# Will this change to a Trainium2 kernel pass its check?

The kernel runs 3 model parts in a row (bertb, ebf, cerebras) on the 8 cores of one Trainium2 chip. It is written with Tile and Bass and kept as a source tree under src/, which a build step joins into one file. The check builds it, runs it in the instruction-level simulator with the race detector on, and compares the outputs with a reference. The source before the change passes.

## The change

~~~diff
--- a/src/bertb/attend.py
+++ b/src/bertb/attend.py
@@ -1,6 +1,7 @@
 from src.bertb import project
-from src.bertb.config import SEG0, T
+from src.bertb.config import LOC, SEG0, T
 from src.bertb.project import windows
+from src.common import exchange
 from src.common.types import ACT, ALU, AX
 CHUNKS = (("a", 0, 256), ("a", 256, 512), ("a", 768, 512), ("b", 256, 480), ("b", 0, 256))
 N_KEY = T // 128
@@ -30,9 +31,9 @@
     nc, att = k.nc, k.s.att
     m, g = units(c)[u][1], unit0(c) + u
     nc.vector.wait_ge(att["mx"], 2 * g + 2)
-    if g >= 4:
-        nc.vector.wait_ge(att["rw"], g - 3)
-    nc.vector.tensor_reduce(k.t["nm"][0:m, g % 4 : g % 4 + 1], k.t["pm"][0:m, 2 * g % 8 : 2 * g % 8 + 2], AX.X, ALU.max, negate=True).then_inc(att["nm"], 1)
+    if g >= 8:
+        nc.vector.wait_ge(att["rw"], g - 7)
+    nc.vector.tensor_reduce(k.t["nm"][0:m, g % 8 : g % 8 + 1], k.t["pm"][0:m, 2 * g % 8 : 2 * g % 8 + 2], AX.X, ALU.max, negate=True).then_inc(att["nm"], 1)
 def turn(k, c, u):
     nc, att = k.nc, k.s.att
     m, g = units(c)[u][1], unit0(c) + u
@@ -40,7 +41,7 @@
     if u == 0 and c >= 2:
         nc.tensor.wait_ge(att["mv"], c - 1)
     row = k.arena.bank(mix_bank(c), 1, m, 128 * u, row0=64)
-    nc.tensor.matmul(row, k.t["nm"][0:m, g % 4 : g % 4 + 1], k.t["ident"][0:m, 0:m], start=True, stop=True).then_inc(att["rw"], 1)
+    nc.tensor.matmul(row, k.t["nm"][0:m, g % 8 : g % 8 + 1], k.t["ident"][0:m, 0:m], start=True, stop=True).then_inc(att["rw"], 1)
 def row_copy(k, c):
     head, q0, nq = CHUNKS[c]
     k.nc.scalar.wait_ge(k.s.att["rw"], unit0(c + 1))
@@ -101,11 +102,16 @@
             by = lambda ap: ap.rearrange("p (g r q) -> p g r q", g=3, r=8)
         op = nc.vector.tensor_tensor(out, by(num), by(t["kept"][:, half, 0:nq]), ALU.mult)
     op.then_inc(att["mv"], 1)
+HALVES = [(c, u, half) for c in range(len(CHUNKS)) for u in range(len(units(c))) for half in range(2)]
+EARLY = 8
+def step(j):
+    return (j - EARLY) * 27 // 20 if j < 28 else 2 * j - 28
 def ahead(c, i):
-    u = len(units(c))
-    if i < 8:
-        return [(score, c, j // 2, j % 2) for j in range(2 * u) if 8 * j // (2 * u) == i]
-    return [(turn, c, j) for j in range(u) if (j == u - 1) == (i == 9)]
+    out = [(score, *HALVES[j]) for j in range(EARLY, len(HALVES)) if step(j) == N_KEY * c + i]
+    if i >= 8 and c + 1 < len(CHUNKS):
+        u = len(units(c + 1))
+        out += [(turn, c + 1, j) for j in range(u) if (j == u - 1) == (i == 9)]
+    return out
 def run(k, item):
     item[0](k, *item[1:])
     if item[0] is score and item[3] == 1:
@@ -119,14 +125,15 @@
     nc.scalar.wait_ge(s.pe, n.pe)
     nc.vector.wait_ge(s.pe, n.pe)
     nc.vector.memset(k.t["mixa"][:, T:], 0.0)
-    for u in range(2):
-        run(k, (score, 0, u, 0))
-        run(k, (score, 0, u, 1))
-        project.values(k, n, u)
+    for c in range(3):
+        for half in HALVES[2 * c : 2 * c + 2]:
+            run(k, (score, *half))
+        project.values(k, n, c)
     turn(k, 0, 0)
     turn(k, 0, 1)
     row_copy(k, 0)
-    project.values(k, n, 2)
+    for half in HALVES[6:EARLY]:
+        run(k, (score, *half))
     nc.tensor.wait_ge(s.act, n.act + 3)
     n = n._replace(pe=n.pe + 3, act=n.act + 3)
     for c in range(len(CHUNKS)):
@@ -137,7 +144,7 @@
             if i == 1 and c:
                 inverse(k, n, c - 1)
                 mix(k, n, c - 1)
-            for item in ahead(c + 1, i) if c + 1 < len(CHUNKS) else ():
+            for item in ahead(c, i):
                 run(k, item)
             product(k, c, i)
             if i + 2 < N_KEY:
@@ -147,7 +154,7 @@
     inverse(k, n, c)
     mix(k, n, c)
     return n._replace(act=n.act + 2 * len(CHUNKS), dve=n.dve + 4)
-def windows_of_a(k, n):
+def send_a(k, n):
     nc, s, t = k.nc, k.s, k.t
     nc.gpsimd.wait_ge(s.att["mv"], 3)
     nc.gpsimd.wait_ge(s.pool, n.pool)
@@ -155,5 +162,13 @@
     nc.gpsimd.tensor_copy(send[:, :, 0:64], t["mixa"][:, 0:SEG0].rearrange("p (r q) -> p r q", r=8)).then_inc(s.pool, 1)
     segs = windows(t["mixa"], SEG0 - 4, 40).rearrange("p (g r) q -> p g r q", g=3)
     nc.gpsimd.tensor_copy(send[:, :, 64:].rearrange("p r (g q) -> p g r q", g=3), segs).then_inc(s.pool, 1)
+    nc.gpsimd.wait_ge(s.pool, n.pool + 2)
+    scatter(k, slice(0, 64), "mix0a")
     return n._replace(pool=n.pool + 2)
+def send_b(k):
+    k.nc.gpsimd.wait_ge(k.s.att["mv"], len(CHUNKS))
+    scatter(k, slice(64, 128), "mix0b")
+def scatter(k, rows, sem):
+    t = k.t
+    exchange.scatter(k, t["recv"][rows, :, 0:LOC], t["send"][rows].rearrange("p r q -> p (r q)"), sem, "R p (S f) -> S p R f")
 
--- a/src/bertb/config.py
+++ b/src/bertb/config.py
@@ -10,6 +10,7 @@
 SEG0 = 512
 LOC = 64 + SEGS * WIN
 TILES = ((0, 64), (64, 120))
+WIDE = 64 + 128
 HALF = LOC // 2
 EPS = 1e-5
 
--- a/src/bertb/ffn.py
+++ b/src/bertb/ffn.py
@@ -1,11 +1,16 @@
-from src.bertb.config import D, EPS, LOC, TILES
+from src.bertb.config import D, EPS, LOC, TILES, WIDE
 from src.bertb.plan import B_DOWN, B_O
 from src.common import norm, stream, transpose
 from src.common.types import ACT, ALU
 from src.common.vec import column
 ORDER = (1, 0)
+COLS = {0: slice(0, 64), 1: slice(64, WIDE)}
 def pair(k, bank, m):
     return k.arena.bank(bank, m, 1024).rearrange("p (b x) -> p b x", b=2)[:, :, 0:384]
+def pads(k, n):
+    for name in ("recv", "x1T", "hidT"):
+        k.nc.gpsimd.memset(k.t[name][:, :, LOC:], 0.0).then_inc(k.s.pool, 1)
+    return n._replace(pool=n.pool + 3)
 def halves(ap):
     return ap.rearrange("p (b x) -> p b x", b=2)
 def project(k, n):
@@ -15,20 +20,22 @@
     nc.tensor.wait_ge(s.first["rows0"], 32)
     nc.tensor.wait_ge(s.att["mx"], 2 * 16)
     for i in ORDER:
-        m = TILES[i][1]
+        m = (64, 128)[i]
         for b in range(2):
             ps = pair(k, 2 * i, m)[:, b]
-            nc.tensor.matmul(ps, t["ident"][0:m, 0:m], t["own"][0:m, i, 384 * b : 384 * b + 384], start=True, stop=False)
+            nc.tensor.matmul(ps, t["ident"][0 : TILES[i][1], 0:m], t["own"][0 : TILES[i][1], i, 384 * b : 384 * b + 384], start=True, stop=False)
             nc.tensor.matmul(ps, t["ones"][0:1, 0:m], t["rows0"][0:1, B_O + 384 * b : B_O + 384 * b + 384], start=False, stop=False)
     for w in wo:
         stream.arrived(nc.tensor, s, w)
-    nc.tensor.wait_ge(s.rx["mix0"], 16)
+    nc.tensor.wait_ge(s.rx["mix0a"], 16)
+    nc.tensor.wait_ge(s.rx["mix0b"], 16)
+    nc.tensor.wait_ge(s.pool, n.pool)
     for i in ORDER:
-        first, m = TILES[i]
+        m = (64, 128)[i]
         for r in range(8):
             for b in range(2):
                 op = nc.tensor.matmul(
-                    pair(k, 2 * i, m)[:, b], t["recv"][:, r, first : first + m], wo[r % 2].tensor[:, r // 2, 384 * b : 384 * b + 384], start=False, stop=r == 7
+                    pair(k, 2 * i, m)[:, b], t["recv"][:, r, COLS[i]], wo[r % 2].tensor[:, r // 2, 384 * b : 384 * b + 384], start=False, stop=r == 7
                 )
         op.then_inc(s.pe, 1)
     return n._replace(pe=n.pe + 2)
@@ -66,21 +73,21 @@
             nc.tensor.wait_ge(s.act, n.act + h - 3)
         ps = k.arena.bank(h % 4, 128, LOC)
         for c in range(6):
-            op = nc.tensor.matmul(ps, w.tensor[:, c, 128 * (h % 6) : 128 * (h % 6) + 128], t["x1T"][:, c, :], start=c == 0, stop=c == 5)
+            op = nc.tensor.matmul(ps, w.tensor[:, c, 128 * (h % 6) : 128 * (h % 6) + 128], t["x1T"][:, c, 0:LOC], start=c == 0, stop=c == 5)
         op.then_inc(s.pe, 1)
         nc.scalar.wait_ge(s.pe, n.pe + h + 1)
         bias = t["vec"][:, column("bertb_b_up") + h : column("bertb_b_up") + h + 1]
-        nc.scalar.activation(out=t["hidT"][:, h, :], in_=ps, func=ACT.Gelu_apprx_tanh, bias=bias).then_inc(s.act, 1)
+        nc.scalar.activation(out=t["hidT"][:, h, 0:LOC], in_=ps, func=ACT.Gelu_apprx_tanh, bias=bias).then_inc(s.act, 1)
     return n._replace(pe=n.pe + 24, act=n.act + 24)
 def down(k, n):
     nc, s, t = k.nc, k.s, k.t
     for i in ORDER:
-        first, m = TILES[i]
+        m = (64, 128)[i]
         for b in range(2):
             ps = pair(k, 4 + 2 * i, m)[:, b]
             nc.tensor.matmul(ps, t["ones"][0:1, 0:m], t["rows0"][0:1, B_DOWN + 384 * b : B_DOWN + 384 * b + 384], start=True, stop=False)
             for c in range(3):
-                x1 = t["x1T"][:, 3 * b + c, first : first + m]
+                x1 = t["x1T"][:, 3 * b + c, COLS[i]]
                 nc.tensor.matmul(ps[:, 128 * c : 128 * c + 128], x1, t["ident"][:], start=False, stop=False)
     for h in range(24):
         w = k.u[f"bertb_down{h // 6}"]
@@ -88,10 +95,10 @@
             stream.arrived(nc.tensor, s, w)
         nc.tensor.wait_ge(s.act, n.act + h + 1)
         for i in ORDER:
-            first, m = TILES[i]
+            m = (64, 128)[i]
             for b in range(2):
                 op = nc.tensor.matmul(
-                    pair(k, 4 + 2 * i, m)[:, b], t["hidT"][:, h, first : first + m], w.tensor[:, h % 6, 384 * b : 384 * b + 384], start=False, stop=h == 23
+                    pair(k, 4 + 2 * i, m)[:, b], t["hidT"][:, h, COLS[i]], w.tensor[:, h % 6, 384 * b : 384 * b + 384], start=False, stop=h == 23
                 )
             if h == 23 or (h % 6 == 5 and i == ORDER[1]):
                 op.then_inc(s.pe, 1)
--- a/src/bertb/plan.py
+++ b/src/bertb/plan.py
@@ -1,5 +1,5 @@
 from concourse import bass
-from src.bertb.config import D, HALF, LOC, T
+from src.bertb.config import D, HALF, LOC, T, WIDE
 from src.common import arena as A
 from src.common.stream import Unit, by_chunks
 from src.common.types import BF16, F32
@@ -15,8 +15,8 @@
         ("qbn", [64, PAD], BF16, 50016),
         ("qb", [128, 8 * HALF], BF16, 52608),
         ("vab", [128, 10, 2, 128], BF16, 54080),
-        ("recv", [128, 8, LOC], BF16, 59200),
-        ("rows0", [1, 2112], BF16, 62144),
+        ("recv", [128, 8, WIDE], BF16, 59200),
+        ("rows0", [1, 2112], BF16, 62272),
         ("own", [120, 2, D], BF16, 67136),
         ("gm_bm", [120, 2, D], BF16, 70208),
         ("pm", [128, 8], F32, 73280),
@@ -32,9 +32,9 @@
     ]
     ffn = [
         ("zhat", [120, 2, D], BF16, 15360),
-        ("x1T", [128, 6, LOC], BF16, 18432),
-        ("hidT", [128, 24, LOC], BF16, 20640),
-        ("tmp", [120, 2, D], F32, 29472),
+        ("x1T", [128, 6, WIDE], BF16, 18432),
+        ("hidT", [128, 24, WIDE], BF16, 20736),
+        ("tmp", [120, 2, D], F32, 29952),
     ]
     return A.table(arena, A.WORK, A.END, first + over_xs + ffn)
 PE_PROJECT, PE_VEC, PE_ATTEND, PE_OUT, PE_NORM, PE_UP, PE_DOWN, PE_END = 0, 16, 19, 22, 24, 28, 52, 57
--- a/src/common/sems.py
+++ b/src/common/sems.py
@@ -13,7 +13,7 @@
     sent: object
     done: object
 ATT = ("sc", "mx", "nm", "rw", "rc", "st", "ex", "av", "mv")
-RX = ("mix0", "key0", "key1", "val0", "val1", "hand", "seg2", "mix2a", "mix2b", "row2a", "row2b", "sum2a", "sum2b", "out0", "out1", "out2a", "out2b")
+RX = ("mix0a", "mix0b", "key0", "key1", "val0", "val1", "hand", "seg2", "mix2a", "mix2b", "row2a", "row2b", "sum2a", "sum2b", "out0", "out1", "out2a", "out2b")
 FIRST = ("pid", "wk", "wq", "wv", "x0", "x1", "x2", "x3", "x4", "vec", "row", "rows0", "xpad", "own", "bcast", "pbpad", "row1", "row2", "vec2", "xs2", "ebf_bias0", "ebf_bias1")
 def alloc(tc):
     new = tc.alloc_semaphore
--- a/src/schedule.py
+++ b/src/schedule.py
@@ -55,10 +55,9 @@
     n = vec.transpose(nc, s, n, k.arena, t["vec_rows"], t["ident"], t["vec"], 0)
     n = taps.gate(k, n)
     n = attend.emit(k, n)
-    n = attend.windows_of_a(k, n)
-    nc.gpsimd.wait_ge(s.att["mv"], len(attend.CHUNKS))
-    nc.gpsimd.wait_ge(s.pool, n.pool)
-    exchange.scatter(k, t["recv"][:], t["send"][:].rearrange("p r q -> p (r q)"), "mix0", "R p (S f) -> S p R f")
+    n = attend.send_a(k, n)
+    attend.send_b(k)
+    n = ffn.pads(k, n)
     n = taps.merge(k, n)
     n = ffn.project(k, n)
     nc.sync.wait_ge(s.pe, n.pe)
@@ -110,7 +109,7 @@
         cer_output.send(k, n, i)
     for i in range(2):
         exchange.collect(k, "out2" + "ab"[i], 1)
-    exchange.leave(k, 13, output.SENDS + ebf_output.SENDS + 2)
+    exchange.leave(k, 14, output.SENDS + ebf_output.SENDS + 2)
 def store(tc, outs, dram, t):
     nc = tc.nc
     with tc.If(nc.partition_id() == 0):
~~~

## Review

The diff widens recv, x1T and hidT to WIDE columns and moves rows0 to 62272, all in src/bertb/plan.py. Which tiles lie beside these in that table, and do the new byte ranges run into a neighbour?

~~~text
$ cat -n src/bertb/plan.py | sed -n '1,70p'
1	from concourse import bass
2	from src.bertb.config import D, HALF, LOC, T
3	from src.common import arena as A
4	from src.common.stream import Unit, by_chunks
5	from src.common.types import BF16, F32
6	PAD = T + 8
7	def tensors(arena):
8	    first = [
9	        ("xs", [128, 10, D], BF16, 0),
10	        ("xT", [128, 6, PAD], BF16, 15360),
11	        ("wkqv", [128, 3, 6, 192], BF16, 30816),
12	        ("ka", [128, T], BF16, 42336),
13	        ("kb", [128, T], BF16, 44896),
14	        ("qa", [128, T], BF16, 47456),
15	        ("qbn", [64, PAD], BF16, 50016),
16	        ("qb", [128, 8 * HALF], BF16, 52608),
17	        ("vab", [128, 10, 2, 128], BF16, 54080),
18	        ("recv", [128, 8, LOC], BF16, 59200),
19	        ("rows0", [1, 2112], BF16, 62144),
20	        ("own", [120, 2, D], BF16, 67136),
21	        ("gm_bm", [120, 2, D], BF16, 70208),
22	        ("pm", [128, 8], F32, 73280),
23	        ("nm", [128, 16], BF16, 73312),
24	        ("y0", [120, 2, D], BF16, 73568),
25	    ]
26	    over_xs = [
27	        ("pt", [128, 4, 512], BF16, 0),
28	        ("mixa", [64, PAD], BF16, 4096),
29	        ("send", [128, 8, LOC], BF16, 6688),
30	        ("rinv", [64, 512], F32, 9632),
31	        ("kept", [64, 2, 480], F32, 11680),
32	    ]
33	    ffn = [
34	        ("zhat", [120, 2, D], BF16, 15360),
35	        ("x1T", [128, 6, LOC], BF16, 18432),
36	        ("hidT", [128, 24, LOC], BF16, 20640),
37	        ("tmp", [120, 2, D], F32, 29472),
38	    ]
39	    return A.table(arena, A.WORK, A.END, first + over_xs + ffn)
40	PE_PROJECT, PE_VEC, PE_ATTEND, PE_OUT, PE_NORM, PE_UP, PE_DOWN, PE_END = 0, 16, 19, 22, 24, 28, 52, 57
41	ATT = {"sc": 32, "mx": 32, "nm": 16, "rw": 16, "rc": 5, "st": 50, "ex": 50, "av": 50, "mv": 5}
42	B_KQV, B_O, B_DOWN = 0, 576, 1344
43	def units(ins):
44	    wo, up, down = ins["bertb_w_o"], ins["bertb_w_up"], ins["bertb_w_down"]
45	    lo, hi = slice(0, 64), slice(64, 128)
46	    out = []
47	    for h in range(2):
48	        a = bass.AP(wo, 128 * h * D, [[D, 64], [192 * D, 4], [1, D]])
49	        b = bass.AP(wo, 64 * D, [[D, 64], [192 * D, 4], [1, D]])
50	        out.append(Unit(f"bertb_wo{h}", [128, 4, D], [(lo, a), (hi, b)], PE_NORM))
51	    for b in range(4):
52	        src = up[:, 768 * b : 768 * b + 768].rearrange("(k p) n -> p k n", p=128)
53	        out.append(Unit(f"bertb_up{b}", [128, 6, 768], by_chunks(src, 3), PE_UP + 6 * b + 6))
54	    for b in range(4):
55	        src = down[768 * b : 768 * b + 768, :].rearrange("(k p) n -> p k n", p=128)
56	        out.append(Unit(f"bertb_down{b}", [128, 6, D], by_chunks(src, 3), PE_DOWN + b + 1 + b // 3))
57	    return out
~~~

The table shows recv at 59200 taking 8*192*2=3072 bytes, so 62272; x1T ends 20736, hidT 29952, and neighbours start there, but other tables were not shown. The diff splits one scatter into two through exchange: how are semaphores done there?

~~~text
$ cat -n src/common/exchange.py | sed -n '1,75p'
1	from concourse import replica_groups as groups
2	N_CORE = 8
3	ARRIVED = 16
4	def scatter(k, out, in_, sem, pattern):
5	    k.nc.gpsimd.remote_dma_broadcast_einops(out, in_, remote_sem=k.s.rx[sem], local_sem=k.s.tx, rearrange=pattern)
6	def gather(k, out, in_, sem, pattern, **sizes):
7	    k.nc.gpsimd.remote_dma_broadcast_einops(out, in_, remote_sem=k.s.rx[sem], local_sem=k.s.tx, repeat=pattern, sizes=sizes or None)
8	def arms(k):
9	    for arm in k.nc.gpsimd.switch_core_id(n=128):
10	        rank = arm.logical % N_CORE
11	        phys = groups.logical_to_physical_core_id(arm.logical - rank)
12	        to = type(arm.pa).from_phys(phys)
13	        mask = groups.get_dma_mask_from_physical(arm.pa.phys, phys)
14	        def send(out, in_, sem):
15	            k.nc.gpsimd.remote_dma(
16	                out_ap=out, in_ap=in_, remote_sem=k.s.rx[sem], local_sem=k.s.sent, pid=to.pnc, routing_id=to.rid, dma_engine_mask=mask
17	            )
18	        yield rank, send
19	def collect(k, sem, count):
20	    for arm in k.nc.gpsimd.switch_core_id(n=128):
21	        if arm.logical % N_CORE == 0:
22	            k.nc.gpsimd.wait_ge(k.s.rx[sem], count * sum(engines(r) for r in range(N_CORE)))
23	    k.nc.gpsimd.nop().then_inc(k.s.done, 1)
24	def leave(k, broadcasts, sends):
25	    for arm in k.nc.gpsimd.switch_core_id(n=128):
26	        k.nc.gpsimd.wait_ge(k.s.sent, engines(arm.logical % N_CORE) * sends)
27	    k.nc.gpsimd.wait_ge(k.s.tx, ARRIVED * broadcasts)
28	def engines(rank):
29	    return 16 if rank < 4 else 8
~~~

Both scatter and gather raise s.tx and rx[sem]; leave waits 16 per broadcast, which the diff moves from 13 to 14. From the schedule.py hunks: in what order do the stages run, and what precedes send_a?

~~~text
$ cat -n src/schedule.py | sed -n '1,80p'
1	from contextlib import ExitStack
2	from src.bertb import attend, ffn, load, output, project
3	from src.bertb import plan as bertb_plan
4	from src.cerebras import attend as cer_attend
5	from src.cerebras import load as cer_load
6	from src.cerebras import mlp as cer_mlp
7	from src.cerebras import out as cer_out
8	from src.cerebras import output as cer_output
9	from src.cerebras import plan as cer_plan
10	from src.cerebras import project as cer_project
11	from src.common import arena as A
12	from src.common import consts, exchange, sems, stream, vec
13	from src.common.kernel import Kernel
14	from src.common.types import BF16, Counts
15	from src.ebf import attend as ebf_attend
16	from src.ebf import gate, hand, merge, mlp, norm_in, taps
17	from src.ebf import load as ebf_load
18	from src.ebf import output as ebf_output
19	from src.ebf import plan as ebf_plan
20	from src.ebf import project as ebf_project
21	def run(tc, ins, outs):
22	    nc = tc.nc
23	    with ExitStack() as stack:
24	        arena = A.Arena(nc, stack)
25	        t = consts.tensors(arena) | bertb_plan.tensors(arena) | ebf_plan.tensors(arena) | cer_plan.tensors(arena)
26	        shapes = {"y0": [1280, 768], "y1": [768, 768], "y1_all": [256, 768], "xpad": [264, 768], "pbpad": [12, ebf_plan.PB]}
27	        dram = {name: nc.dram_tensor(f"{name}_rows", shape, BF16) for name, shape in shapes.items()}
28	        pid = nc.sync.partition_id()
29	        units = stream.place(arena, bertb_plan.units(ins) + ebf_plan.units(ins, dram["pbpad"], pid) + cer_plan.units(ins, pid))
30	        k = Kernel(nc, sems.alloc(tc), t, units, arena, ins, dram)
31	        done = {(k.s.done, 1): [dram["y0"][:]], (k.s.done, 2): [dram["y1"][:]], (k.s.done, 3): [t["y2_all0"][:]]}
32	        rest = [x[:] for name, x in t.items() if name != "y2_all0"] + [u.tensor[:] for u in units.values()]
33	        done[k.s.done, 4] = rest + [arena.psum[:]] + [dram[x][:] for x in ("y1_all", "xpad", "pbpad")]
34	        with tc.tile_critical(name="stack", done=done):
35	            n = bertb(k, pid)
36	            n = ebf(k, n, pid)
37	            cerebras(k, n, pid)
38	        store(tc, outs, dram, t)
39	def bertb(k, pid):
40	    nc, s, t = k.nc, k.s, k.t
41	    n = Counts()
42	    consts.load_id(nc, s, t)
43	    load.first_act(k)
44	    load.first_sync(k)
45	    n = consts.emit(nc, s, n, t)
46	    load.rows_sync(k)
47	    load.own_sync(k, pid)
48	    vec.load(nc, s, k.ins, t["vec_rows"])
49	    cer_load.columns(k, pid)
50	    ebf_load.position_bias(k)
51	    stream.load(nc, s, [u for u in k.u.values() if u.after <= bertb_plan.PE_OUT])
52	    n = project.frames(k, n)
53	    n = project.emit(k, n)
54	    n = project.half_of_b(k, n)
55	    n = vec.transpose(nc, s, n, k.arena, t["vec_rows"], t["ident"], t["vec"], 0)
56	    n = taps.gate(k, n)
57	    n = attend.emit(k, n)
58	    n = attend.windows_of_a(k, n)
59	    nc.gpsimd.wait_ge(s.att["mv"], len(attend.CHUNKS))
60	    nc.gpsimd.wait_ge(s.pool, n.pool)
61	    exchange.scatter(k, t["recv"][:], t["send"][:].rearrange("p r q -> p (r q)"), "mix0", "R p (S f) -> S p R f")
62	    n = taps.merge(k, n)
63	    n = ffn.project(k, n)
64	    nc.sync.wait_ge(s.pe, n.pe)
65	    ebf_load.rows(k)
66	    stream.load(nc, s, [u for u in k.u.values() if bertb_plan.PE_OUT < u.after <= ebf_plan.PE_ATTEND])
67	    n = ffn.norm_a(k, n)
68	    before_up = n
69	    ffn.up(k, n)
70	    n = ffn.down(k, before_up)
71	    n = ffn.norm_m(k, n, 1, bertb_plan.PE_END - 1)
72	    return taps.select(k, n)
73	def ebf(k, n, pid):
74	    n = norm_in.emit(k, n)
75	    n = ebf_project.keys(k, n)
76	    n = ebf_project.values(k, n)
77	    ebf_project.send(k, n)
78	    n = ffn.norm_m(k, n, 0, bertb_plan.PE_END)
79	    output.send(k, n)
80	    n = gate.up(k, n)
~~~

From the names scatter, gather, s.tx, mix0 and the pool semaphore in the diff and in exchange.py: which lines in src/ send broadcasts, wait on tx, or touch recv, hidT, x1T and rows0?

~~~text
$ grep -rnE 'exchange\.(scatter|gather)|s\.tx|mix0|"recv"|"hidT"|"x1T"|"rows0"|s\.pool, n\.pool' src
src/ebf/norm_in.py:10:    nc.scalar.wait_ge(s.pool, n.pool + 3)
src/ebf/hand.py:7:    nc.gpsimd.wait_ge(s.tx, 80)
src/ebf/hand.py:10:    exchange.gather(k, k.dram["y1_all"][:, :], x, "seg2", "R p f -> S (R p) f")
src/ebf/hand.py:14:    nc.scalar.wait_ge(s.pool, n.pool + 3)
src/ebf/hand.py:23:    exchange.gather(k, t["hand_all"][:].rearrange("p r c q -> p r (c q)"), t["hand_own"][:].rearrange("p c q -> p (c q)"), "hand", "R p f -> S p R f")
src/ebf/mlp.py:12:    nc.scalar.wait_ge(s.pool, n.pool + 3)
src/ebf/project.py:46:    nc.gpsimd.wait_ge(s.tx, 16)
src/ebf/project.py:52:        exchange.gather(k, to, mine, f"key{i}", "R p f -> S p R f")
src/ebf/project.py:57:        exchange.gather(k, t["value_all"][:, :, part], t["value_own"][:, part], f"val{i}", "R (g i) f -> S (R i) g f", g=6)
src/ebf/gate.py:56:    nc.vector.wait_ge(s.pool, n.pool + 1)
src/ebf/taps.py:6:    k.nc.gpsimd.wait_ge(k.s.pool, n.pool)
src/ebf/taps.py:14:    k.nc.gpsimd.wait_ge(k.s.pool, n.pool + 1)
src/schedule.py:60:    nc.gpsimd.wait_ge(s.pool, n.pool)
src/schedule.py:61:    exchange.scatter(k, t["recv"][:], t["send"][:].rearrange("p r q -> p (r q)"), "mix0", "R p (S f) -> S p R f")
src/common/consts.py:28:    nc.gpsimd.wait_ge(s.pool, n.pool + 2)
src/common/exchange.py:5:    k.nc.gpsimd.remote_dma_broadcast_einops(out, in_, remote_sem=k.s.rx[sem], local_sem=k.s.tx, rearrange=pattern)
src/common/exchange.py:7:    k.nc.gpsimd.remote_dma_broadcast_einops(out, in_, remote_sem=k.s.rx[sem], local_sem=k.s.tx, repeat=pattern, sizes=sizes or None)
src/common/exchange.py:27:    k.nc.gpsimd.wait_ge(k.s.tx, ARRIVED * broadcasts)
src/common/sems.py:16:RX = ("mix0", "key0", "key1", "val0", "val1", "hand", "seg2", "mix2a", "mix2b", "row2a", "row2b", "sum2a", "sum2b", "out0", "out1", "out2a", "out2b")
src/common/sems.py:17:FIRST = ("pid", "wk", "wq", "wv", "x0", "x1", "x2", "x3", "x4", "vec", "row", "rows0", "xpad", "own", "bcast", "pbpad", "row1", "row2", "vec2", "xs2", "ebf_bias0", "ebf_bias1")
src/cerebras/mlp.py:19:        nc.vector.wait_ge(s.pool, n.pool + 2 * i + 2)
src/cerebras/mlp.py:72:        exchange.scatter(k, t["sum_all"][:, :, i, :], t["part"][:, i, :], "sum2" + "ab"[i], "R p (S c) -> S p R c")
src/cerebras/attend.py:38:        exchange.gather(k, t["mix_all"][:, :, part], t["mix_own"][:, part], sem, "R p f -> S p R f")
src/cerebras/load.py:21:    nc.gpsimd.wait_ge(s.pool, n.pool + 1)
src/cerebras/load.py:26:    nc.vector.wait_ge(s.pool, n.pool + 3)
src/cerebras/out.py:24:        exchange.gather(k, t["row_all"][:, :, i, :].bitcast(F32), t["row_own"][:, i, :].bitcast(F32), "row2" + "ab"[i], "R p f -> S p R f")
src/bertb/project.py:10:    nc.gpsimd.wait_ge(s.pool, n.pool)
src/bertb/project.py:13:    nc.gpsimd.wait_ge(s.pool, n.pool + 4)
src/bertb/project.py:16:    nc.gpsimd.wait_ge(s.pool, n.pool + 6)
src/bertb/project.py:22:    rows = k.t["rows0"][0:1, B_KQV : B_KQV + 576].rearrange("p (i c) -> p i c", i=3)
src/bertb/project.py:65:        bias = t["rows0"][0:1, B_KQV + 192 * j : B_KQV + 192 * j + 128]
src/bertb/project.py:90:        op = accumulate(nc, ps, [(t["ones"][0:1, 0:128], t["rows0"][0:1, B_KQV + 384 : B_KQV + 512])], start=False)
src/bertb/plan.py:18:        ("recv", [128, 8, LOC], BF16, 59200),
src/bertb/plan.py:19:        ("rows0", [1, 2112], BF16, 62144),
src/bertb/plan.py:35:        ("x1T", [128, 6, LOC], BF16, 18432),
src/bertb/plan.py:36:        ("hidT", [128, 24, LOC], BF16, 20640),
src/bertb/ffn.py:15:    nc.tensor.wait_ge(s.first["rows0"], 32)
src/bertb/ffn.py:22:            nc.tensor.matmul(ps, t["ones"][0:1, 0:m], t["rows0"][0:1, B_O + 384 * b : B_O + 384 * b + 384], start=False, stop=False)
src/bertb/ffn.py:25:    nc.tensor.wait_ge(s.rx["mix0"], 16)
src/bertb/ffn.py:31:                    pair(k, 2 * i, m)[:, b], t["recv"][:, r, first : first + m], wo[r % 2].tensor[:, r // 2, 384 * b : 384 * b + 384], start=False, stop=r == 7
(51 lines in all)
~~~

The grep shows two counted waits on tx besides leave: 16 at src/ebf/project.py:46 and 80 at src/ebf/hand.py:7, neither of them in the diff, while send_a and send_b now make two broadcasts for one. What does the wait of 16 guard, and which tiles does the code behind it write?

~~~text
$ cat -n src/ebf/project.py | sed -n '1,62p'
1	from src.common import exchange, stream
2	from src.common.mm import accumulate, cols, pair
3	from src.common.types import ACT, ALU
4	from src.common.vec import column
5	from src.ebf.config import D, LOC, OWN, own
6	from src.ebf.plan import B_V
7	def keys(k, n):
8	    nc, s, t = k.nc, k.s, k.t
9	    w = k.u["ebf_k"]
10	    stream.arrived(nc.tensor, s, w)
11	    nc.tensor.wait_ge(s.dve, n.dve - 3)
12	    nc.tensor.wait_ge(s.act, n.act - 3)
13	    bias = cols(t["vec"], column("ebf_b_k"), 6)
14	    for m in range(6):
15	        if m >= 2:
16	            nc.tensor.wait_ge(s.act if m % 2 else s.dve, (n.act if m % 2 else n.dve) + m // 2)
17	        ps = k.arena.bank(2 + m % 2, 128, LOC)
18	        accumulate(nc, ps, [(w.tensor[:, c, 128 * m : 128 * m + 128], t["haT"][:, c, :]) for c in range(6)]).then_inc(s.pe, 1)
19	        dst = t["key_own"][:, m, :].rearrange("p (g q) -> p g q", g=3)
20	        if m % 2:
21	            nc.scalar.wait_ge(s.pe, n.pe + m + 1)
22	            nc.scalar.activation(out=dst, in_=own(ps), func=ACT.Identity, bias=bias[m]).then_inc(s.act, 1)
23	        else:
24	            nc.vector.wait_ge(s.pe, n.pe + m + 1)
25	            nc.vector.tensor_scalar(dst, own(ps), bias[m], None, ALU.add).then_inc(s.dve, 1)
26	    return n._replace(pe=n.pe + 6, dve=n.dve + 3, act=n.act + 3)
27	def values(k, n):
28	    nc, s, t = k.nc, k.s, k.t
29	    w = k.u["ebf_v"]
30	    stream.arrived(nc.tensor, s, w)
31	    nc.tensor.wait_ge(s.first["row1"], 48)
32	    nc.vector.tensor_copy(t["ha_own"][:].rearrange("p c (g q) -> p c g q", g=3), t["haT"][:].rearrange("p c (g q) -> p c g q", g=3)[:, :, :, 4:36]).then_inc(s.dve, 1)
33	    nc.tensor.wait_ge(s.dve, n.dve + 1)
34	    for b in range(2):
35	        ps = pair(k.arena, 6, OWN)[:, b]
36	        part = slice(384 * b, 384 * b + 384)
37	        accumulate(nc, ps, [(t["ones"][0:1, 0:OWN], t["rows1"][0:1, B_V + 384 * b : B_V + 384 * b + 384])], stop=False)
38	        accumulate(nc, ps, [(t["ha_own"][:, c, :], w.tensor[:, c, part]) for c in range(6)], start=False).then_inc(s.pe, 1)
39	    nc.vector.wait_ge(s.pe, n.pe + 1)
40	    nc.vector.tensor_copy(t["value_own"][:, 0:384], pair(k.arena, 6, OWN)[:, 0]).then_inc(s.dve, 1)
41	    nc.scalar.wait_ge(s.pe, n.pe + 2)
42	    nc.scalar.copy(t["value_own"][:, 384:], pair(k.arena, 6, OWN)[:, 1]).then_inc(s.act, 1)
43	    return n._replace(pe=n.pe + 2, dve=n.dve + 2, act=n.act + 1)
44	def send(k, n):
45	    nc, s, t = k.nc, k.s, k.t
46	    nc.gpsimd.wait_ge(s.tx, 16)
47	    for i in range(2):
48	        nc.gpsimd.wait_ge(s.dve, n.dve - 3 + i)
49	        nc.gpsimd.wait_ge(s.act, n.act - 3 + 2 * i)
50	        part = slice(3 * i, 3 * i + 3)
51	        to, mine = t["key_all"][:, :, part].rearrange("p r m q -> p r (m q)"), t["key_own"][:, part].rearrange("p m q -> p (m q)")
52	        exchange.gather(k, to, mine, f"key{i}", "R p f -> S p R f")
53	    nc.gpsimd.wait_ge(s.dve, n.dve)
54	    nc.gpsimd.wait_ge(s.act, n.act)
55	    for i in range(2):
56	        part = slice(384 * i, 384 * i + 384)
57	        exchange.gather(k, t["value_all"][:, :, part], t["value_own"][:, part], f"val{i}", "R (g i) f -> S (R i) g f", g=6)
58	def queries(k, n):
59	    nc, s, t = k.nc, k.s, k.t
60	    w = k.u["ebf_q"]
61	    stream.arrived(nc.tensor, s, w)
62	    bias = cols(t["vec"], column("ebf_b_q"), 6)
~~~

Beside the wait of 16, src/ebf/hand.py:7 waits for tx 80, which is five broadcasts of 16. Which accesses lie behind that wait, and which broadcasts precede it?

~~~text
$ cat -n src/ebf/hand.py | sed -n '1,30p'
1	from src.common import exchange, norm
2	from src.common.mm import halves
3	from src.ebf.config import EPS
4	def emit(k, n):
5	    nc, s, t = k.nc, k.s, k.t
6	    m, x = 32, t["y1"][0:32, :]
7	    nc.gpsimd.wait_ge(s.tx, 80)
8	    nc.gpsimd.wait_ge(s.dve, n.dve)
9	    nc.gpsimd.wait_ge(s.act, n.act)
10	    exchange.gather(k, k.dram["y1_all"][:, :], x, "seg2", "R p f -> S (R p) f")
11	    nc.vector.wait_ge(s.dve, n.dve)
12	    nc.vector.wait_ge(s.act, n.act)
13	    norm.stats(nc, s, n.dve, n.pool, halves(x), t["stat"], m, 0, EPS, t["par"])
14	    nc.scalar.wait_ge(s.pool, n.pool + 3)
15	    norm.normalize(nc, s, t["xhat3"][:], x, t["stat"], m, 0)
16	    nc.tensor.wait_ge(s.act, n.act + 1)
17	    for c in range(6):
18	        op = nc.tensor.transpose(k.arena.bank16(0, 128, m, m * c), t["xhat3"][:, 128 * c : 128 * c + 128], t["ident"][0:m, 0:m])
19	    op.then_inc(s.pe, 1)
20	    nc.vector.wait_ge(s.pe, n.pe + 1)
21	    nc.vector.tensor_copy(t["hand_own"][:].rearrange("p c q -> p (c q)"), k.arena.bank16(0, 128, 6 * m)).then_inc(s.dve, 1)
22	    nc.gpsimd.wait_ge(s.dve, n.dve + 4)
23	    exchange.gather(k, t["hand_all"][:].rearrange("p r c q -> p r (c q)"), t["hand_own"][:].rearrange("p c q -> p (c q)"), "hand", "R p f -> S p R f")
24	    return n._replace(dve=n.dve + 4, pool=n.pool + 3, act=n.act + 1, pe=n.pe + 1)
~~~

The tx waits raise the question how a broadcast counts and how a wait is judged when several increments may meet it. Which lines in lib/concourse speak of a semaphore race or of the local semaphore of a broadcast?

~~~text
$ grep -rnE '[Ss]emaphore race|local_sem|SemaphoreRace|sem_race' lib/concourse
(library or docs, not printed)
~~~

src/ebf/project.py:46 waits tx 16 ahead of the key gathers, and src/ebf/hand.py:7 waits 80 ahead of the seg2 gather; the hits in lib/concourse include race_detector.pyi:42, SemaphoreRace, and 102, local_sem_id. Open question: is a wait below the total of two unordered broadcasts reported?

~~~text
$ grep -rnE '.*' lib/concourse/race_detector.pyi
(library or docs, not printed)
~~~

The lines read of race_detector.pyi did not answer whether such a wait is reported. For the waits of 16 and 80 against two broadcasts from send_a and send_b: which lines under docs state the rule on semaphore races or on the order of broadcasts?

~~~text
$ grep -rnE '[Ss]emaphore ?[Rr]ace|race detector|remote_dma_broadcast|which increments|concurrent incr|unordered incr' docs
(library or docs, not printed)
~~~

The hits in docs do not state how a wait of 16 on tx is judged while the two broadcasts of send_a and send_b can each raise tx. Which library lines speak of SemaphoreRace, of unordered increments, or of a limit of sends in flight?

~~~text
$ grep -rnE 'SemaphoreRace|[Ss]emaphore race|unordered (increments|updates)|(increments|updates) (that|which|of|from) (different|several|two|other)|partial count|(sends|broadcasts) in flight|outstanding (sends|broadcasts|remote)' lib/concourse
(library or docs, not printed)
~~~

The hits name SemaphoreRace as an error without its rule, so that stays open. From rows0 moving to 62272 and hidT growing, with send at 6688: which tiles with offsets does the later ebf plan, as named in src/schedule.py line 25, lay over these bytes?

~~~text
$ grep -rnE '^ +\("[a-z0-9A-Z_]+", \[.*\], [A-Z0-9]+, [0-9A-Z]' src/ebf
src/ebf/plan.py:27:            ("rows1", [1, 2304], BF16, 0),
src/ebf/plan.py:28:            ("mixn", [128, D], BF16, 4608),
src/ebf/plan.py:29:            ("mixT1", [128, 6, LOC], BF16, 6144),
src/ebf/plan.py:30:            ("aT", [128, 12, LOC], BF16, 9632),
src/ebf/plan.py:31:            ("uT", [128, 12, LOC], BF16, 12512),
src/ebf/plan.py:32:            ("cT", [128, 12, LOC], BF16, 15392),
src/ebf/plan.py:33:            ("sq", [128, 12, LOC], BF16, 18272),
src/ebf/plan.py:34:            ("mean_g", [128, LOC], F32, 21152),
src/ebf/plan.py:35:            ("var_g", [LOC, 2], F32, 21632),
src/ebf/plan.py:36:            ("diag_g", [LOC, LOC], F32, 27840),
src/ebf/plan.py:37:            ("gated", [128, 12, MID], BF16, 22112),
src/ebf/plan.py:38:            ("pairT", [128, 12, MID], BF16, 24576),
src/ebf/plan.py:39:            ("mT", [128, 12, OWN], BF16, 15392),
src/ebf/plan.py:40:            ("ones_f", [128, 128], F32, 27328),
src/ebf/plan.py:41:            ("prob", [128, 2, D], BF16, 29344),
src/ebf/plan.py:42:            ("probT", [128, 2, 6, 128], BF16, 32416),
src/ebf/plan.py:43:            ("key_all", [128, 8, 6, OWN], BF16, 35648),
src/ebf/plan.py:44:            ("value_all", [128, 6, D], BF16, 44864),
src/ebf/plan.py:45:            ("xhat", [LOC, D], BF16, 54080),
src/ebf/plan.py:46:            ("haT", [128, 6, LOC], BF16, 55616),
src/ebf/plan.py:47:            ("hgT", [128, 6, LOC], BF16, 57056),
src/ebf/plan.py:48:            ("key_own", [128, 6, OWN], BF16, 58496),
src/ebf/plan.py:49:            ("value_own", [OWN, D], BF16, 59648),
src/ebf/plan.py:50:            ("qT", [128, 6, LOC], BF16, 61184),
src/ebf/plan.py:51:            ("x2", [OWN, D], BF16, 65792),
src/ebf/plan.py:52:            ("xhat2", [OWN, D], BF16, 67328),
src/ebf/plan.py:53:            ("h2T", [128, 6, OWN], BF16, 68864),
src/ebf/plan.py:54:            ("hid1T", [128, 12, OWN], BF16, 70016),
src/ebf/plan.py:55:            ("y1", [OWN, D], BF16, 61184),
src/ebf/plan.py:56:            ("hand_all", [128, 8, 6, 32], BF16, 62720),
src/ebf/plan.py:57:            ("max_sum", [LOC, 24], F32, 27232),
src/ebf/plan.py:58:            ("sel", [LOC, OWN], BF16, 27040),
src/ebf/plan.py:59:            ("ha_own", [128, 6, OWN], BF16, 68864),
src/ebf/plan.py:60:            ("xhat3", [32, D], BF16, 54080),
src/ebf/plan.py:61:            ("hand_own", [128, 6, 32], BF16, 58496),
~~~

The ebf table puts key_all at 35648. In the diff tmp at 29952 takes 2*768*4=6144 bytes, so it ends at 36096 instead of 35616, 448 bytes into key_all, which other cores fill by key0. Which lines of src/bertb/ffn.py write or read tmp, and at which tile index?

~~~text
$ cat -n src/bertb/ffn.py | sed -n '35,114p'
35	def norm_a(k, n):
36	    nc, s, t = k.nc, k.s, k.t
37	    gain = [t["vec"][:, column("bertb_g_a") + c : column("bertb_g_a") + c + 1] for c in range(6)]
38	    bias = [t["vec"][:, column("bertb_b_a") + c : column("bertb_b_a") + c + 1] for c in range(6)]
39	    for o, i in enumerate(ORDER):
40	        m = TILES[i][1]
41	        nc.vector.wait_ge(s.pe, n.pe - 1 + o)
42	        norm.stats(nc, s, n.dve + 3 * o, n.pool + 3 * o, pair(k, 2 * i, m), t["stat"], m, 16 * i, EPS, t["par"])
43	    for o, i in enumerate(ORDER):
44	        m = TILES[i][1]
45	        nc.scalar.wait_ge(s.pool, n.pool + 3 * o + 3)
46	        norm.normalize(nc, s, halves(t["zhat"][0:m, i, :]), pair(k, 2 * i, m), t["stat"], m, 16 * i)
47	    for o, i in enumerate(ORDER):
48	        first, m = TILES[i]
49	        outs = [t["x1T"][:, c, first : first + m] for c in range(6)]
50	        nc.tensor.wait_ge(s.act, n.act + o + 1)
51	        transpose.to_psum(nc, s, k.arena, t["zhat"][:, i, :], t["ident"], m, (4 + 2 * o, 5 + 2 * o))
52	        nc.vector.wait_ge(s.pe, n.pe + 2 * o + 1)
53	        transpose.out_dve(nc, s, k.arena, outs, gain, bias, m, 4 + 2 * o)
54	        nc.scalar.wait_ge(s.pe, n.pe + 2 * o + 2)
55	        transpose.out_act(nc, s, k.arena, outs, gain, bias, m, 5 + 2 * o)
56	    return n._replace(dve=n.dve + 12, pool=n.pool + 6, act=n.act + 8, pe=n.pe + 4)
57	def up(k, n):
58	    nc, s, t = k.nc, k.s, k.t
59	    nc.tensor.wait_ge(s.dve, n.dve)
60	    nc.tensor.wait_ge(s.act, n.act)
61	    for h in range(24):
62	        w = k.u[f"bertb_up{h // 6}"]
63	        if h % 6 == 0:
64	            stream.arrived(nc.tensor, s, w)
65	        if h >= 4:
66	            nc.tensor.wait_ge(s.act, n.act + h - 3)
67	        ps = k.arena.bank(h % 4, 128, LOC)
68	        for c in range(6):
69	            op = nc.tensor.matmul(ps, w.tensor[:, c, 128 * (h % 6) : 128 * (h % 6) + 128], t["x1T"][:, c, :], start=c == 0, stop=c == 5)
70	        op.then_inc(s.pe, 1)
71	        nc.scalar.wait_ge(s.pe, n.pe + h + 1)
72	        bias = t["vec"][:, column("bertb_b_up") + h : column("bertb_b_up") + h + 1]
73	        nc.scalar.activation(out=t["hidT"][:, h, :], in_=ps, func=ACT.Gelu_apprx_tanh, bias=bias).then_inc(s.act, 1)
74	    return n._replace(pe=n.pe + 24, act=n.act + 24)
75	def down(k, n):
76	    nc, s, t = k.nc, k.s, k.t
77	    for i in ORDER:
78	        first, m = TILES[i]
79	        for b in range(2):
80	            ps = pair(k, 4 + 2 * i, m)[:, b]
81	            nc.tensor.matmul(ps, t["ones"][0:1, 0:m], t["rows0"][0:1, B_DOWN + 384 * b : B_DOWN + 384 * b + 384], start=True, stop=False)
82	            for c in range(3):
83	                x1 = t["x1T"][:, 3 * b + c, first : first + m]
84	                nc.tensor.matmul(ps[:, 128 * c : 128 * c + 128], x1, t["ident"][:], start=False, stop=False)
85	    for h in range(24):
86	        w = k.u[f"bertb_down{h // 6}"]
87	        if h % 6 == 0:
88	            stream.arrived(nc.tensor, s, w)
89	        nc.tensor.wait_ge(s.act, n.act + h + 1)
90	        for i in ORDER:
91	            first, m = TILES[i]
92	            for b in range(2):
93	                op = nc.tensor.matmul(
94	                    pair(k, 4 + 2 * i, m)[:, b], t["hidT"][:, h, first : first + m], w.tensor[:, h % 6, 384 * b : 384 * b + 384], start=False, stop=h == 23
95	                )
96	            if h == 23 or (h % 6 == 5 and i == ORDER[1]):
97	                op.then_inc(s.pe, 1)
98	    return n._replace(pe=n.pe + 29, act=n.act + 24)
99	def norm_m(k, n, i, pe):
100	    nc, s, t = k.nc, k.s, k.t
101	    m = TILES[i][1]
102	    col = lambda c: t["stat"][0:m, 16 * i + c : 16 * i + c + 1]
103	    ps, tmp = pair(k, 4 + 2 * i, m), t["tmp"][0:m, i, :]
104	    nc.vector.wait_ge(s.first["bcast"], 32)
105	    nc.vector.wait_ge(s.pe, pe)
106	    norm.stats(nc, s, n.dve, n.pool, ps, t["stat"], m, 16 * i, EPS, t["par"], shift=False)
107	    nc.vector.wait_ge(s.dve, n.dve + 3)
108	    nc.vector.scalar_tensor_tensor(halves(tmp), ps, col(norm.MEAN), halves(t["gm_bm"][0:m, 0, :]), ALU.subtract, ALU.mult).then_inc(s.dve, 1)
109	    nc.vector.wait_ge(s.dve, n.dve + 4)
110	    nc.vector.wait_ge(s.pool, n.pool + 2)
111	    nc.vector.scalar_tensor_tensor(t["y0"][0:m, i, :], tmp, col(norm.RSTD), t["gm_bm"][0:m, 1, :], ALU.mult, ALU.add).then_inc(s.dve, 1)
112	    return n._replace(dve=n.dve + 5, pool=n.pool + 2)
~~~

The lines of src/bertb/ffn.py answer it: norm_m writes and reads tmp[0:m, i, :] in full (lines 103 to 111), so tile 1 reaches 36096, into key_all. Two hazards stand: the uncorrected tx counts and this overlap. The detector's own rule for a semaphore race was not found. Which fault does the run of the changed kernel report first?

## Verdict

1. send_a and send_b replace one scatter by two. Each raises the shared s.tx (src/common/exchange.py:5), by 16 as leave counts it (line 27). The diff moves leave to 14.
2. src/ebf/project.py:46 still waits for tx 16. Before, a single broadcast preceded it, so 16 was the total. Now 2*16=32 can arrive, so 16 is no longer the total. The receive waits on mix0a and mix0b concern arrival here, not the end of this core's sends.
3. src/ebf/hand.py:7 still waits for 80. Before, 1+2+2=5 broadcasts gave 80; now 6 give 96, so different sets can meet it.
4. The moved tmp starts at 29952 and, 6144 bytes long, ends at 36096, past the start of key_all at 35648 (src/ebf/plan.py:43). norm_m uses tmp tile 1, 33024 to 36096, and key0 of rank 0 on another core writes from 35648. No line read orders that write after norm_m on the receiver: likely a data race too.
5. recv ends at 62272 where rows0 starts; rows0 ends at 66496, below own at 67136; x1T and hidT abut. These are closed within that table.
6. The attend order, nm ring and PSUM use stay open, unread.
7. The wait at line 46 runs ahead of the key0 gather at line 52, so the semaphore fault likely comes first. The detector's rule was not read.

Forecast: semaphore race.

## The check

~~~text
tile_stack_bertb_ebf_cerebras.py: 41 modules, 1892 lines
E   concourse.bass_interp.WorkerRaceCondition: Worker process crashed during simulation: 1 (exit code 1), 2 (exit code 1), 3 (exit code 1), 4 (exit code 1), 5 (exit code 1), 6 (exit code 1), 7 (exit code 1), 8 (exit code 1)
E   Worker 1 raised bass_rust.SemaphoreRace: Pool (I-1974) waits for semaphore $162 tx >= 16, which can be met by Pool (I-1288) (incremented it to 16) and also by Pool (I-1290) (incremented it to 32): on hardware the wait may pass after either.
E   (The other workers' errors are in this exception's `raised`, and on stderr.)
1 failed
~~~

## Finding the cause

The run named tx at the wait of 16 in src/ebf/project.py:46, met by two broadcasts, which settles that hazard. The overlap of tmp with key_all is still open. Where does lib/concourse define remote_dma_broadcast_einops?

~~~text
$ grep -rnE remote_dma_broadcast_einops lib/concourse
(library or docs, not printed)
~~~

The grep pointed to lib/concourse/bass.py:811 and lib/concourse/bass_core_rust.pyi:284 for the definition, the first calling on to another layer at line 830. Does the text at bass.py say that a broadcast waits for its receivers, and how its local semaphore counts?

~~~text
$ cat -n lib/concourse/bass.py | sed -n '808,870p'
(library or docs, not printed)
~~~

The lines of bass.py pass the call on and do not say whether a broadcast waits for its receivers, so the overlap of tmp with key_all stays open and untested. The message names the tx counts alone. Does raising both waits by the one extra broadcast of 16 let the run go past src/ebf/project.py:46 and src/ebf/hand.py:7?

Worker 1, core 0, raised SemaphoreRace on Pool: the wait tx >= 16 can be met by the instruction that raised tx to 16 and by the one that raised it to 32. The wait is src/ebf/project.py:46. In the change, send_a and send_b in src/bertb/attend.py each issue a scatter, and src/common/exchange.py:5 gives both the local semaphore tx, so two broadcasts, 2*16=32, precede the wait where one, 16, did before. The change raised the count in leave to 14 but left this wait and the one in src/ebf/hand.py:7. There the sends are the 2 scatters, 2 key gathers and 2 value gathers, 6*16=96, against the old 5*16=80. The patch raises both waits to the total that precedes them.

~~~diff
--- a/src/ebf/hand.py
+++ b/src/ebf/hand.py
@@ -4,7 +4,7 @@
 def emit(k, n):
     nc, s, t = k.nc, k.s, k.t
     m, x = 32, t["y1"][0:32, :]
-    nc.gpsimd.wait_ge(s.tx, 80)
+    nc.gpsimd.wait_ge(s.tx, 96)
     nc.gpsimd.wait_ge(s.dve, n.dve)
     nc.gpsimd.wait_ge(s.act, n.act)
     exchange.gather(k, k.dram["y1_all"][:, :], x, "seg2", "R p f -> S (R p) f")
--- a/src/ebf/project.py
+++ b/src/ebf/project.py
@@ -43,7 +43,7 @@
     return n._replace(pe=n.pe + 2, dve=n.dve + 2, act=n.act + 1)
 def send(k, n):
     nc, s, t = k.nc, k.s, k.t
-    nc.gpsimd.wait_ge(s.tx, 16)
+    nc.gpsimd.wait_ge(s.tx, 32)
     for i in range(2):
         nc.gpsimd.wait_ge(s.dve, n.dve - 3 + i)
         nc.gpsimd.wait_ge(s.act, n.act - 3 + 2 * i)
~~~

The semaphore race on tx should be gone, at 32 and at 96. The check likely passes, unless the bytes that tmp tile 1 now shares with key_all are reported as a data race between norm_m on one core and key0 of core 0.

~~~text
tile_stack_bertb_ebf_cerebras.py: 41 modules, 1892 lines
E   concourse.bass_interp.WorkerRaceCondition: Worker process crashed during simulation: 2 (exit code 1), 3 (exit code 1), 4 (exit code 1), 5 (exit code 1), 6 (exit code 1), 7 (exit code 1)
E   Worker 2 raised bass_rust.RaceCondition: Multi-core race on timed_kernel/key_all_147: prior op issued by core 1, current op issued by core 0 (detected on core 1)
E   WRITE(timed_kernel/key_all_147) without proper synchronization with prior op READ(timed_kernel/tmp_128) which is core 1 DVE instruction #111, but this WRITE is only synchronized with core 1 DVE instructions through #94.
E   Prior Instruction I-1858 : DVE TensorScalarPtr wait:S[pool]>=51 out=[dt.bfloat16@timed_kernel/y0_119_set+768:[[1536, 120], [1, 768]]] in=[dt.float32@timed_kernel/tmp_128_set+768:[[1536, 120], [1, 768]], dt.float32@timed_kernel/stat_103_set+30:[[32, 120], [1, 1]], dt.bfloat16@timed_kernel/gm_bm_116_set+768:[[1536, 120], [1, 768]]] op0=AluOpType.mult reverse0=False op1=AluOpType.add reverse1=False apply_transpose=False is_tensor_scalar_addr=False is_scalar_tensor_tensor=True is_tensor_tensor_scan=False negate_second_output=False  update:S[dve]++1 layer=timed_kernel
E   Current Instruction I-1975 :  PL RemoteDMABroadcastHostgenTriggerAnt wait:S[act]>=64 out=[dt.bfloat16@timed_kernel/key_all_147_set:[[4608, 128], [576, 8], [1, 288]]] in=[dt.bfloat16@timed_kernel/key_own_152_set:[[576, 128], [1, 288]]] contiguous_bytes=576 remote_sem=146 remote_sem_name=rx_key0 local_sem_update=SyncUpdate(sync_type='semaphore', id=162, ant_name='tx', update_mode='sem-add-imm', update_value=16, update_reg=None) src_stride_d=0 src_stride_i=262144 src_stride_j=0 dst_stride_s=1152 dst_stride_i=262144 dst_stride_j=0 dim_i=128 dim_j=1 dst_shared=False cce=0 cce_dtype=0 replica_group_size=8 port_peer_only=False  layer=timed_kernel
E   Prior READ AP: PhysicalAccessPattern(ap=[[1536, 120], [1, 768]], offset=768, dtype=dt.float32, dynamic_ap_info=None, memref='timed_kernel/tmp_128', memsetref='timed_kernel/tmp_128_set', shape_register=None, bass_ap=None)
E   Current WRITE AP: PhysicalAccessPattern(ap=[[4608, 128], [1, 288]], offset=0, dtype=dt.bfloat16, dynamic_ap_info=None, memref='timed_kernel/key_all_147', memsetref='timed_kernel/key_all_147_set', shape_register=None, bass_ap=None)
E   Shadow view of prior READ:1076
E   Shadow view of current WRITE:1415
E   Prior Instruction Traceback:
E     File "test_sim_stack_bertb_ebf_cerebras.py", line 1161, in test_tile_stack_bertb_ebf_cerebras
E       _rtest()
E     File "test_sim_stack_bertb_ebf_cerebras.py", line 867, in test_tile_stack_bertb_ebf_cerebras
E       _ret = tile_stack_bertb_ebf_cerebras_kernel(tc, ins, outs)
E     File "src/main.py:15, in tile_stack_bertb_ebf_cerebras_kernel
E       schedule__run(tc, ins, outs)
E     File "src/schedule.py:35, in schedule__run
E       n = schedule__bertb(k, pid)
E     File "src/schedule.py:70, in schedule__bertb
E       n = bertb_ffn__norm_m(k, n, 1, bertb_plan__PE_END - 1)
E     File "src/bertb/ffn.py:118, in bertb_ffn__norm_m
E       nc.vector.scalar_tensor_tensor(t["y0"][0:m, i, :], tmp, col(common_norm__RSTD), t["gm_bm"][0:m, 1, :], common_types__ALU.mult, common_types__ALU.add).then_inc(s.dve, 1)
E   Current Instruction Traceback:
E     File "test_sim_stack_bertb_ebf_cerebras.py", line 1161, in test_tile_stack_bertb_ebf_cerebras
E       _rtest()
E     File "test_sim_stack_bertb_ebf_cerebras.py", line 867, in test_tile_stack_bertb_ebf_cerebras
E       _ret = tile_stack_bertb_ebf_cerebras_kernel(tc, ins, outs)
E     File "src/main.py:15, in tile_stack_bertb_ebf_cerebras_kernel
E       schedule__run(tc, ins, outs)
E     File "src/schedule.py:36, in schedule__run
E       n = schedule__ebf(k, n, pid)
E     File "src/schedule.py:76, in schedule__ebf
E       ebf_project__send(k, n)
E     File "src/ebf/project.py:52, in ebf_project__send
E       common_exchange__gather(k, to, mine, f"key{i}", "R p f -> S p R f")
E     File "src/common/exchange.py:7, in common_exchange__gather
E       k.nc.gpsimd.remote_dma_broadcast_einops(out, in_, remote_sem=k.s.rx[sem], local_sem=k.s.tx, repeat=pattern, sizes=sizes or None)
E     File "concourse/bass.py", line 830, in remote_dma_broadcast_einops
E   (The other workers' errors are in this exception's `raised`, and on stderr.)
1 failed
~~~

The result answers the question in part: the wait of 32 on tx no longer raises on core 0, since key0 was issued behind it, but nothing shows that the wait of 96, which counts the key and value gathers too, was reached. The overlap is real, as core 0 writes key_all over tmp tile 1 on core 1. Does tmp back at 29472, which lies over the last hidT blocks, end the race without opening one against the reads of hidT?

Worker 2 raised RaceCondition: core 0's key0 gather (src/ebf/project.py:52) writes key_all on core 1, unordered with the read of tmp tile 1 in norm_m (src/bertb/ffn.py:118). key_all starts at 35648 (src/ebf/plan.py:43). Before the change tmp ended at 29472+2*768*4=35616, below it. The hunk in src/bertb/plan.py widened hidT and moved tmp to 29952, so tile 1 ends at 36096, 448 bytes into key_all. At 29472 tile 1 takes 32544 to 35616, clear of both tensors. Tile 0 takes 29472 to 32544 and shares 29472 to 29952 with hidT, whose blocks 22 and 23 are read in down. norm_m for tile 0 waits for PE_END, 57, which the last matmul of down raises, before it writes tmp.

~~~diff
--- a/src/bertb/plan.py
+++ b/src/bertb/plan.py
@@ -34,7 +34,7 @@
         ("zhat", [120, 2, D], BF16, 15360),
         ("x1T", [128, 6, WIDE], BF16, 18432),
         ("hidT", [128, 24, WIDE], BF16, 20736),
-        ("tmp", [120, 2, D], F32, 29952),
+        ("tmp", [120, 2, D], F32, 29472),
     ]
     return A.table(arena, A.WORK, A.END, first + over_xs + ffn)
 PE_PROJECT, PE_VEC, PE_ATTEND, PE_OUT, PE_NORM, PE_UP, PE_DOWN, PE_END = 0, 16, 19, 22, 24, 28, 52, 57
~~~

The race between key_all and tmp should be gone, because tmp ends at 35616 again, and tile 0 is written over hidT after the PE_END wait. The check likely passes; the values of the attention order have not been compared yet.

~~~text
tile_stack_bertb_ebf_cerebras.py: 41 modules, 1892 lines
Relative error of output 0 in the simulator: 3.541e-03
Relative error of output 1 in the simulator: 5.658e-03
Relative error of output 2 in the simulator: 6.308e-03
1 passed
~~~

The fix was run again with one part left out at a time (lines of the changed kernel):
- src/bertb/plan.py:37: needed; without it: E   concourse.bass_interp.WorkerRaceCondition: Worker process crashed during simulation: 2 (exit code 1), 3 (exit code 1), 4 (exit code 1), 5 (exit code 1), 6 (exit code 1), 7 (exit code 1), 8 (exit c
- src/ebf/hand.py:7: needed; without it: E   concourse.bass_interp.WorkerRaceCondition: Worker process crashed during simulation: 1 (exit code 1), 2 (exit code 1), 3 (exit code 1), 4 (exit code 1), 5 (exit code 1), 6 (exit code 1), 7 (exit c
- src/ebf/project.py:46: needed; without it: E   concourse.bass_interp.WorkerRaceCondition: Worker process crashed during simulation: 1 (exit code 1), 2 (exit code 1), 3 (exit code 1), 4 (exit code 1), 5 (exit code 1), 6 (exit code 1), 7 (exit c

## Why

src/bertb/attend.py now issues two scatters, send_a and send_b, each raising tx by 16, while the waits at src/ebf/project.py:46 and src/ebf/hand.py:7 stayed at 16 and 80. The first run raised SemaphoreRace on tx >= 16, which increments to 16 and to 32 could meet. In src/bertb/plan.py, tmp, moved to 29952, ended at 36096, past key_all's start at 35648. With the waits at 32 and 96, the run raised RaceCondition between core 0's key0 write and core 1's read of tmp. The first try had left this overlap, already computed, in place. Leaving out any one of the three mended lines gave WorkerRaceCondition; those printed lines stop short of the race's name. Before the change and in the passing version, both waits equalled the tx total of the broadcasts ahead and tmp ended below key_all.

Read before the verdict: src/bertb/plan.py:1-70, src/common/exchange.py:1-75, src/schedule.py:1-80, src/ebf/project.py:1-62, src/ebf/hand.py:1-30, src/bertb/ffn.py:35-114.
